# Will this change to a Trainium2 kernel pass its check?

The kernel runs 3 model parts in a row (gpt2xl, stablelm, starcoder3) on the 8 cores of one Trainium2 chip. It is written with Tile and Bass and kept as a source tree under src/, which a build step joins into one file. The check builds it, runs it in the instruction-level simulator with the race detector on, and compares the outputs with a reference. The source before the change passes.

## The change

~~~diff
--- a/src/schedule.py
+++ b/src/schedule.py
@@ -1,5 +1,5 @@
 from concourse import mybir
-from src.common import consts, exchange
+from src.common import consts, exchange, warm
 from src.common.lines import section
 from src.common.stream import tiled
 from src.gpt2xl import attention, down, exchanges, finish, front, head24, loads, norm2, pads, project, up, vectors
@@ -88,6 +88,7 @@
     block(m, x, 5, low)
 def ahead(m, x):
     with section(m, "ahead") as s:
+        weights(m, s, [(m.wo3, "starcoder3_w_o")])
         wide = lambda name: m.ins["starcoder3_" + name][None, :].partition_broadcast(24)
         m.stream.load(s, m.b3w, [(m.b3w[:, a:a + n], wide(name)) for a, name, n in ((0, "b_q", 384), (384, "b_k", 32), (416, "b_v", 32))])
         ready = ahead2.hidden(m, s, m.bank[4:7])
@@ -96,64 +97,56 @@
     with section(m, "ahead_b") as s:
         ahead2.down(m, s, 1, m.bank[1:3], ready)
     enter3.gather_parts(m, x, 1)
-    m.todo.add(hidden2.units(m, m.bank[5:8]))
+    m.todo.add(hidden2.units(m, m.bank[5:8]) + down2.units(m, (m.bank[7], m.bank[5], m.bank[6])))
     with section(m, "finish_b") as s:
-        m.todo.fill(s, 2)
+        m.todo.fill(s, 3)
         finish.run(m, s, (2, 3, 4, 5), m.bank[0:4], c1.CHUNKS)
         enter3.selectors(m, s)
+        m.todo.fill(s, 4)
 def starcoder3_enter(m, x):
     down2.scatter_a(m, x)
+    exchanges.gather_rest(m, x)
     with section(m, "rows3") as s:
         mark = enter3.sums(m, s, m.bank[4])
         enter3.own_columns(m, s, mark)
-        weights(m, s, [(m.wo3, "starcoder3_w_o")], m.pe.mark())
         m.stream.load(s, m.bo3w, [(m.bo3w, m.ins["starcoder3_b_o"][None, :].partition_broadcast(24))])
         m.todo.fill(s)
         mark = enter3.centre(m, s, enter3.spread(m, s, mark, m.bank[0]), m.bank[0])
         m.todo.fill(s)
         project3.run(m, s, enter3.turn(m, s, mark, m.bank[1]), m.bank[2])
     project3.scatter(m, x)
-    exchanges.gather_rest(m, x)
+    exchanges.store_y0(m)
     with section(m, "wait3") as s:
-        m.todo.fill(s, 5)
+        m.todo.fill(s, 6)
+        m.todo.flush(s)
+    assert not m.todo.units
+    for n in range(2):
+        down2.scatter_b(m, x, n)
 def starcoder3_attend(m, x):
-    todo, past, new = m.todo, m.bank[1:3], m.bank[3]
+    past, new = m.bank[1:3], m.bank[3]
     with section(m, "scores3") as s:
-        turned = rotary3.key(m, s)
-        q = rotary3.query(m, s, m.bank[0])
-        views, marks = scores3.past_scores(m, s, q, past)
-        todo.fill(s)
-        new_mark = scores3.new_scores(m, s, rotary3.key_columns(m, s, m.bank[4], turned), new)
-        todo.fill(s)
-        todo.flush(s)
-        m.sp.wait(new_mark)
-    assert not todo.units
-    exchanges.store_y0(m)
-    todo.add(down2.units(m, m.bank[5:8]))
-    with section(m, "values3") as s:
         m.act.tick(m.nc.scalar.activation(m.warm, m.minus_half, mybir.ActivationFunctionType.Exp))
         s.last(m.act, m.warm, m.minus_half)
+        turned = rotary3.key(m, s)
+        views, marks = scores3.past_scores(m, s, rotary3.query(m, s, m.bank[0]), past)
+        new_mark = scores3.new_scores(m, s, rotary3.key_columns(m, s, m.bank[4], turned), new)
+        m.sp.wait(new_mark)
+    exchanges.store_rest(m)
+    with section(m, "values3") as s:
         mark = scores3.minus_max(m, s, views, marks, new_mark, new, past, m.bank[0])
-        todo.fill(s)
         marks = scores3.exponentials(m, s, views, mark, new, past)
-        todo.fill(s)
-        values3.run(m, s, marks, m.bank[4], m.bank[0])
+        values3.run(m, s, marks, m.bank[4], m.bank[5])
     values3.gather(m, x)
-    for n in range(2):
-        with section(m, f"down2_{n}") as s:
-            todo.fill(s, 2 * n)
-            todo.flush(s)
-        down2.scatter_b(m, x, n)
+    with section(m, "finish2") as s:
+        down2.finish(m, s, m.bank[0])
+        warm.keep(m, s, m.bank[7], 8)
+    down2.send(m, x)
 def starcoder3_leave(m, x):
     with section(m, "output3") as s:
-        output3.run(m, s, m.bank[4])
+        output3.run(m, s, m.bank[6])
     output3.gather(m, x)
-    with section(m, "finish2") as s:
-        down2.finish(m, s, m.bank[0])
-    down2.send(m, x)
-    exchanges.store_rest(m)
+    down2.store(m)
     output3.store(m)
-    down2.store(m)
 def phase(m, sems, outs, *stages):
     with exchange.opened(m, outs, sems) as cc:
         x = exchange.Phase(m, cc)
@@ -171,5 +164,5 @@
     phase(m, 3, m.h2T, gpt2xl_middle)
     gpt2xl_up(m)
     phase(m, 13, [*m.recv, m.h1T, m.y0all, m.p16, m.p8], gpt2xl_down, ahead)
-    phase(m, 11, [m.recvA, m.recvB, m.q72, m.kn, m.vn, m.mixall, m.y0rest, m.y1a, m.y1b, m.y2], starcoder3_enter, starcoder3_attend, starcoder3_leave)
+    phase(m, 12, [m.recvA, m.recvB, m.q72, m.kn, m.vn, m.mixall, m.y0rest, m.y1a, m.y1b, m.y2], starcoder3_enter, starcoder3_attend, starcoder3_leave)
 
--- a/src/stablelm/ahead.py
+++ b/src/stablelm/ahead.py
@@ -35,6 +35,5 @@
               for a in (1024 * n, 1024 * n + 512)]
     outs, mark = gemm.beside(m, s, c.NA, 512, banks, chains, ready[0], later={3: ready[1]})
     for g, line in enumerate((m.dve, m.act)):
-        a = 1024 * n + 512 * g
-        flip.copied(m, s, line, m.partA[:, a:a + 512], outs[g], mark, banks[g])
+        flip.copied(m, s, line, m.partA[n][:, 512 * g:512 * g + 512], outs[g], mark, banks[g])
 
--- a/src/stablelm/down.py
+++ b/src/stablelm/down.py
@@ -27,7 +27,8 @@
 def units(m, banks):
     return [partial(chunk, m, n, banks[n % len(banks)]) for n in range(4)]
 def scatter_a(m, x):
-    x.scatter(m.recvA, m.partA, "R (S a) n -> S (R a) n")
+    for n in range(2):
+        x.scatter(m.recvA[:, 1024 * n:1024 * n + 1024], m.partA[n], "R (S a) n -> S (R a) n")
 def scatter_b(m, x, n):
     x.scatter(m.recvB[:, 1024 * n:1024 * n + 1024], m.part2[n], "R (S a) n -> S (R a) n")
 def finish(m, s, bank):
--- a/src/stablelm/hidden.py
+++ b/src/stablelm/hidden.py
@@ -5,12 +5,12 @@
 from src.stablelm import config as c
 ACT = mybir.ActivationFunctionType
 ALU = mybir.AluOpType
-def gate_weights(m, s, *after):
+def gate_weights(m, s):
+    m.stream.load(s, m.wg, tiled(m.wg, m.ins["stablelm_w_gate"][:, 0:640]))
+def up_weights(m, s):
     g, u = m.ins["stablelm_w_gate"], m.ins["stablelm_w_up"]
-    m.stream.load(s, m.wg, tiled(m.wg, g[:, 0:640]), *after)
+    m.stream.load(s, m.wu, tiled(m.wu, u[:, 0:640]))
     m.stream.load(s, m.wgu, tiled(m.wgu[:, :, 0:64], g[:, 640:704]) + tiled(m.wgu[:, :, 64:128], u[:, 640:704]))
-def up_weights(m, s):
-    m.stream.load(s, m.wu, tiled(m.wu, m.ins["stablelm_w_up"][:, 0:640]))
 def units(m, banks):
     chains = [(f, up) for f in range(c.FT) for up in (False, True)][:2 * c.FT - 1]
     return [partial(chain, m, f, up, banks[n % len(banks)]) for n, (f, up) in enumerate(chains)]
--- a/src/stablelm/plan.py
+++ b/src/stablelm/plan.py
@@ -13,7 +13,7 @@
     m.h1T = p("h1T", "F", 11136, [128, 16, 256])
     m.siluA = p("siluA", "F", 3072, [128, c.FT, c.NA], F32)
     m.hidA = p("hidA", "B", 41504, [128, c.FT, c.NA])
-    m.partA = p("partA", "F", 0, [64, c.D])
+    m.partA = [p(f"partA{n}", "F", 2048 * n, [64, c.D // 2]) for n in range(2)]
     m.recvA = p("recvA", "F", 4736, [64, c.D])
     m.hid2 = p("hid2", "G", 0, [128, c.FT, c.NB])
     m.silu = [p(f"silu{i}", "G", 1536 + 512 * i, [128, c.NB], F32) for i in range(2)]
--- a/src/starcoder3/enter.py
+++ b/src/starcoder3/enter.py
@@ -4,9 +4,8 @@
 from src.starcoder3 import config as c
 ALU = mybir.AluOpType
 def gather_parts(m, x, n):
-    cols = slice(1024 * n, 1024 * n + 1024)
-    x.gather(m.p16[:, cols], m.partA[1:33:2, cols], "R p n -> S (R p) n")
-    x.gather(m.p8[64 * n:64 * n + 64, :], m.partA[33:49:2, cols], "R p n -> S (R p) n")
+    x.gather(m.p16[:, 1024 * n:1024 * n + 1024], m.partA[n][1:33:2, :], "R p n -> S (R p) n")
+    x.gather(m.p8[64 * n:64 * n + 64, :], m.partA[n][33:49:2, :], "R p n -> S (R p) n")
 def selectors(m, s):
     src = m.ident.rearrange("p (g t) -> p g t", g=4).unsqueeze(2).to_broadcast([128, 4, 4, 32])
     mark = m.dve.tick(m.nc.vector.tensor_copy(m.spread.rearrange("p g (h t) -> p g h t", h=4), src))
~~~

## Review

The diff moves the m.todo fills, adds down2.units to the hidden2.units backlog in the ahead phase and lets them share m.bank[5:8]. The first question is where todo, its fill and flush, and the functions named units are defined, and which other lines of src use them.

~~~text
$ grep -rnE 'todo|def units|def fill|def flush|import .*[Bb]acklog|class Backlog' src
src/schedule.py:99:    m.todo.add(hidden2.units(m, m.bank[5:8]))
src/schedule.py:101:        m.todo.fill(s, 2)
src/schedule.py:111:        m.todo.fill(s)
src/schedule.py:113:        m.todo.fill(s)
src/schedule.py:118:        m.todo.fill(s, 5)
src/schedule.py:120:    todo, past, new = m.todo, m.bank[1:3], m.bank[3]
src/schedule.py:125:        todo.fill(s)
src/schedule.py:127:        todo.fill(s)
src/schedule.py:128:        todo.flush(s)
src/schedule.py:130:    assert not todo.units
src/schedule.py:132:    todo.add(down2.units(m, m.bank[5:8]))
src/schedule.py:137:        todo.fill(s)
src/schedule.py:139:        todo.fill(s)
src/schedule.py:144:            todo.fill(s, 2 * n)
src/schedule.py:145:            todo.flush(s)
src/common/backlog.py:2:class Backlog:
src/common/backlog.py:7:    def fill(self, s, n=1):
src/common/backlog.py:12:    def flush(self, s):
src/common/lines.py:27:    def fill(self, done):
src/common/tables.py:2:from src.common.backlog import Backlog
src/common/tables.py:16:    m.silu_free, m.silu_ready, m.todo = [(), ()], [None, None], Backlog()
src/build.py:25:    out, todo = set(), list(nodes)
src/build.py:26:    while todo:
src/build.py:27:        n = todo.pop()
src/build.py:33:            todo += [x for x in ast.walk(n) if isinstance(x, ast.NamedExpr)]
src/build.py:39:            todo += ast.iter_child_nodes(n)
src/gpt2xl/scores.py:14:    nc, todo, mark, mx = m.nc, pieces(half), None, m.mx[slot % 2]
src/gpt2xl/scores.py:15:    for used, (i, kh, n, col) in list(enumerate(todo))[3 * part:3 * part + 3]:
src/gpt2xl/loads.py:7:    todo = []
src/gpt2xl/loads.py:10:        todo += tiled(dst[:, :, at:at + n], m.ins["gpt2xl_" + name][:, cols])
src/gpt2xl/loads.py:11:    return m.stream.load(s, dst, todo)
src/stablelm/down.py:27:def units(m, banks):
src/stablelm/hidden.py:14:def units(m, banks):
~~~

The grep placed Backlog in src/common/backlog.py line 2, held as m.todo at tables.py line 16, and units at hidden.py line 14 and down.py line 27. This read opens hidden.py: which tiles, banks and marks does each chain write or wait for?

~~~text
$ cat -n src/stablelm/hidden.py | sed -n '1,60p'
1	from functools import partial
2	from concourse import mybir
3	from src.common import gemm
4	from src.common.stream import tiled
5	from src.stablelm import config as c
6	ACT = mybir.ActivationFunctionType
7	ALU = mybir.AluOpType
8	def gate_weights(m, s, *after):
9	    g, u = m.ins["stablelm_w_gate"], m.ins["stablelm_w_up"]
10	    m.stream.load(s, m.wg, tiled(m.wg, g[:, 0:640]), *after)
11	    m.stream.load(s, m.wgu, tiled(m.wgu[:, :, 0:64], g[:, 640:704]) + tiled(m.wgu[:, :, 64:128], u[:, 640:704]))
12	def up_weights(m, s):
13	    m.stream.load(s, m.wu, tiled(m.wu, m.ins["stablelm_w_up"][:, 0:640]))
14	def units(m, banks):
15	    chains = [(f, up) for f in range(c.FT) for up in (False, True)][:2 * c.FT - 1]
16	    return [partial(chain, m, f, up, banks[n % len(banks)]) for n, (f, up) in enumerate(chains)]
17	def chain(m, f, up, bank, s):
18	    w, cols = (m.wgu, slice(0, 128)) if f == 5 else (m.wu if up else m.wg, slice(128 * f, 128 * f + 128))
19	    ps, tmp, r = bank.f32[:, 0:c.NB], m.silu[f % 2], c.frows(f)
20	    mark = gemm.chain(m, s, ps, bank, [(w[:, k, cols], m.h1T[:, 4:12, 16 * k:16 * k + 16]) for k in range(c.KT)])
21	    def follow(s):
22	        if not up:
23	            m.act.wait(mark, *m.silu_free[f % 2])
24	            m.silu_ready[f % 2] = m.act.tick(m.nc.scalar.activation(tmp[0:r, :], ps[0:r, :], ACT.Silu))
25	            bank.freed = (m.silu_ready[f % 2],)
26	            s.last(m.act, bank.f32, tmp)
27	        if up or f == 5:
28	            m.dve.wait(mark, m.silu_ready[f % 2])
29	            for here, there in ((slice(0, 64), slice(64, 128)), (slice(64, 128), slice(0, 64))):
30	                inst = m.nc.vector.tensor_tensor(m.hid2[0:r, f, there], tmp[0:r, here], ps[128 - r:128, here], ALU.mult)
31	            d = m.dve.tick(inst)
32	            bank.freed, m.silu_free[f % 2] = (d,), (d,)
33	            s.last(m.dve, bank.f32, tmp, m.hid2)
34	    return follow
~~~

The same grep placed the second units function at down.py line 27, which the diff now adds to the backlog with the bank tuple m.bank[7], m.bank[5], m.bank[6]. What does chunk write and on which engine, what does it wait for, and what do finish, send and store touch?

~~~text
$ cat -n src/stablelm/down.py | sed -n '1,70p'
1	from functools import partial
2	import ml_dtypes
3	import numpy as np
4	from concourse import bass, mybir
5	from src.common import flip, gemm
6	from src.common.consts import rows_of
7	from src.stablelm import config as c
8	ALU = mybir.AluOpType
9	OWN = slice(64, 96)
10	def load_selectors(m, s):
11	    table = np.zeros((8, 32, c.NA + c.NB), np.float32)
12	    for r in range(8):
13	        for a in range(16):
14	            table[r, a, 16 * r + a if r < 4 else 64 + 16 * r + a] = 1
15	            if r < 4:
16	                table[r, 16 + a, 64 + 16 * r + a] = 1
17	    t = m.nc.inline_tensor(table.astype(ml_dtypes.bfloat16), "t_selectors")
18	    m.stream.load(s, m.sel, [(m.sel[OWN, :], t[bass.ds(m.pid, 1)].rearrange("r p n -> (r p) n"))])
19	def residual(m, cols, a):
20	    sel, y, cut = m.sel[OWN, cols], m.y0[OWN, :], min(512, c.DIN - a)
21	    return [(sel, y[:, a:a + cut], 0)] + ([(sel, y[:, 0:512 - cut], cut)] if cut < 512 else [])
22	def chunk(m, n, bank, s):
23	    a, ps = 512 * n, bank.f32[:, 0:512]
24	    pairs = [(m.hid2[0:c.frows(f), f, :], m.wd2[0:c.frows(f), f, a:a + 512], 0) for f in range(c.FT)]
25	    mark = gemm.chain(m, s, ps, bank, pairs + residual(m, slice(64, 192), a))
26	    return lambda s: flip.copied(m, s, (m.dve, m.act)[n % 2], m.part2[n // 2][:, a % 1024:a % 1024 + 512], ps, mark, bank)
27	def units(m, banks):
28	    return [partial(chunk, m, n, banks[n % len(banks)]) for n in range(4)]
29	def scatter_a(m, x):
30	    x.scatter(m.recvA, m.partA, "R (S a) n -> S (R a) n")
31	def scatter_b(m, x, n):
32	    x.scatter(m.recvB[:, 1024 * n:1024 * n + 1024], m.part2[n], "R (S a) n -> S (R a) n")
33	def finish(m, s, bank):
34	    m.pe.wait(*bank.freed)
35	    for k, (lhsT, src) in enumerate(((m.pick8[0:64, 16:48], m.recvA), (rows_of(m, 8, 32), m.recvB))):
36	        for g in range(4):
37	            inst = m.nc.tensor.matmul(bank.f32[32 * g:32 * g + 32, :], lhsT, src[:, 512 * g:512 * g + 512], start=not k, stop=k == 1,
38	                                      tile_position=(0, 32 * g))
39	    mark = m.pe.tick(inst)
40	    s.last(m.pe, m.pick, m.pick8, m.recvA, m.recvB, bank.f32)
41	    marks = [flip.copied(m, s, (m.dve, m.act)[g % 2], m.y1[:, 512 * g:512 * g + 512], bank.f32[32 * g:32 * g + 24, :], mark, bank)
42	             for g in range(4)]
43	    bank.freed = tuple(marks)
44	def send(m, x):
45	    for dst, rows in ((m.y1a, slice(0, 8)), (m.y1b, slice(8, 24))):
46	        x.gather(dst, m.y1[rows, :], "R a n -> S (R a) n")
47	def store(m):
48	    for to, src in ((0, m.y1a), (64, m.y1b[64:128, :]), (128, m.y1b[0:64, :])):
49	        m.nc.sync.dma_start(m.outs[1][to:to + 64, :], src, cond=m.pid == 0, max_dma_last_dim=2048)
~~~

The same grep placed class Backlog at backlog.py line 2, with fill at line 7 and flush at line 12. How many units does one fill take, and what does flush do when the last unit ran in an earlier section?

~~~text
$ cat -n src/common/backlog.py | sed -n '1,20p'
1	from collections import deque
2	class Backlog:
3	    def __init__(self):
4	        self.units, self.late = deque(), None
5	    def add(self, units):
6	        self.units += units
7	    def fill(self, s, n=1):
8	        for _ in range(min(n, len(self.units))):
9	            follow = self.units.popleft()(s)
10	            self.flush(s)
11	            self.late = follow
12	    def flush(self, s):
13	        if self.late:
14	            self.late(s)
15	        self.late = None
~~~

The three reads answered: fill at backlog.py line 9 starts a unit before line 10 runs the previous follow, so chunk's matmuls on hid2 (down.py lines 24-25) are issued before the last hidden follow writes hid2[:, 5] (hidden.py line 30). The hazards are that read, shared banks, partA offsets, the wo3 placement and the semaphore count. Does the PE wait of gemm.chain cover hid2?

~~~text
$ cat -n src/common/gemm.py | sed -n '1,45p'
1	from concourse import mybir
2	def chain(m, s, out, bank, pairs, *ready):
3	    m.pe.wait(*ready, *bank.freed)
4	    n = len(pairs)
5	    for k, (lhsT, rhs, *at) in enumerate(pairs):
6	        to = out[:, at[0]:at[0] + rhs.shape[-1]] if at else out
7	        inst = m.nc.tensor.matmul(to, lhsT, rhs, start=k == 0, stop=k == n - 1)
8	    mark = m.pe.tick(inst)
9	    _listed(m, s, [bank], pairs)
10	    return mark
11	def _listed(m, s, banks, pairs):
12	    seen = set()
13	    for t in (*(bank.f32 for bank in banks), *(t for pair in pairs for t in pair[:2])):
14	        if t.tensor.name not in seen:
15	            seen.add(t.tensor.name)
16	            s.last(m.pe, t)
17	def twins(m, s, rows, cols, bank, pairs, *ready, later=None):
18	    parts = [bank.f32[a:a + rows, 0:cols] for a in (0, 64)]
19	    m.pe.wait(*ready, *bank.freed)
20	    n = len(pairs)
21	    for k, (lhsT, rhs) in enumerate(pairs):
22	        m.pe.wait((later or {}).get(k))
23	        inst = m.nc.tensor.matmul(parts[k % 2], lhsT, rhs, start=k < 2, stop=k >= n - 2, tile_position=(0, 64 * (k % 2)))
24	    mark = m.pe.tick(inst)
25	    _listed(m, s, [bank], pairs)
26	    return parts, mark
27	def beside(m, s, rows, cols, banks, chains, *ready, later=None):
28	    outs = [bank.f32[a:a + rows, 0:cols] for bank, a in zip(banks, (0, 64))]
29	    m.pe.wait(*ready, *banks[0].freed, *banks[1].freed)
30	    for k in range(max(map(len, chains))):
31	        m.pe.wait((later or {}).get(k))
32	        for g in range(2):
33	            for lhsT, rhs, *at in chains[g][k:k + 1]:
34	                a = at[0] if at else 0
35	                inst = m.nc.tensor.matmul(outs[g][:, a:a + rhs.shape[-1]], lhsT, rhs, start=k == 0, stop=k == len(chains[g]) - 1,
36	                                          tile_position=(lhsT.start_partition(), 64 * g))
37	    mark = m.pe.tick(inst)
38	    _listed(m, s, banks, [*chains[0], *chains[1]])
39	    return outs, mark
40	def summed(m, s, out, low, high, tmp, mark, bank):
41	    m.act.wait(mark)
42	    a = m.act.tick(m.nc.scalar.copy(tmp, low))
43	    m.dve.wait(a)
44	    d = m.dve.tick(m.nc.vector.tensor_tensor(out, tmp, high, mybir.AluOpType.add))
45	    bank.freed = (a, d)
~~~

The PE wait at gemm.py line 3 takes only ready and bank.freed, and chunk passes no ready, so hid2 has no wait of its own there. Since schedule.py takes section from src.common.lines, that file is read next: do section entry, wait, tick and last order accesses inside one section, or only at its edges?

~~~text
$ cat -n src/common/lines.py | sed -n '1,80p'
1	from contextlib import contextmanager
2	class Line:
3	    def __init__(self, m, name, engine, step=1):
4	        self.name, self.e, self.sem, self.step = name, engine, m.tc.alloc_semaphore("line_" + name), step
5	        self.n, self.seen, self.part = 0, {}, None
6	    def tick(self, inst):
7	        inst.then_inc(self.sem, self.step)
8	        self.n += self.step
9	        return self, self.n, self.part
10	    def wait(self, *marks):
11	        for mark in marks:
12	            if mark is None or mark[2] != self.part or self.seen.get(mark[0].name, 0) >= mark[1]:
13	                continue
14	            self.seen[mark[0].name] = mark[1]
15	            self.e.wait_ge(mark[0].sem, mark[1])
16	    def mark(self):
17	        return self, self.n, self.part
18	    def settle(self):
19	        self.wait(self.mark())
20	class Section:
21	    def __init__(self, m, serial):
22	        self.m, self.ends, self.serial = m, {}, serial
23	    def last(self, line, *tensors):
24	        for t in tensors:
25	            name = t.tensor.name
26	            self.ends.setdefault(name, [self.m.arena.whole[name], {}])[1][line.name] = (line, line.n)
27	    def fill(self, done):
28	        for t, by in self.ends.values():
29	            for line, n in by.values():
30	                done.setdefault((line.sem, n), []).append(t)
31	        for line in self.m.lines:
32	            if line.n:
33	                done.setdefault((line.sem, line.n), [])
34	@contextmanager
35	def section(m, name):
36	    done, s = {}, Section(m, m.sections)
37	    m.sections += 1
38	    for line in m.lines:
39	        line.n, line.seen, line.part = 0, {}, s.serial
40	    with m.tc.tile_critical(name=name, done=done):
41	        yield s
42	        s.fill(done)
43	def make(m):
44	    nc = m.nc
45	    m.sections = 0
46	    m.pe, m.act, m.dve, m.pool, m.sp = (
47	        Line(m, n, e) for n, e in (("pe", nc.tensor), ("act", nc.scalar), ("dve", nc.vector), ("pool", nc.gpsimd), ("sp", nc.sync)))
48	    m.lines = [m.pe, m.act, m.dve, m.pool, m.sp]
~~~

lines.py line 40 makes each section a tile_critical, and line 12 drops marks of other sections; in wait3 the PE line's wait before chunk 0 is for the silu mark of unit 8 on m.bank[7], so the kernel gives chunk 0 no wait for hid2[:, 4] and hid2[:, 5]. From that, what does lib say of the race detector and of unwritten reads?

~~~text
$ grep -rnE '[Uu]ninit|[Rr]ace.?(detect|cond|check)|detect_race|happens.before|vector.clock|unwritten|stale' lib/concourse
(library or docs, not printed)
~~~

The listing was cut at 40 of 251 lines and shows detect_race_conditions on by default in bass.py and no refusal of stale reads, so which report comes first stays open. The diff also loads m.wo3 already in ahead: where are wo3, wg, wu, wgu, hid2, part2, silu and wd2 placed, and who shares their bytes?

~~~text
$ grep -rnE 'wo3|"(wg|wu|wgu|wd2|hid2|part2|y0|sel|y1|wd|w3|recvB|h1T|siluA|hidA)"|f"(silu|part2)|def (p|place|put)\(|hidden2\.|up_weights|gate_weights|down2\.' src
src/starcoder3/output.py:10:    pairs = [(one, m.x3own), (one, m.bo3w)] + [(m.mixc[:, h, :], m.wo3[:, h, :]) for h in range(24)]
src/starcoder3/plan.py:3:def place(m):
src/starcoder3/plan.py:8:    m.w3 = p("w3", "B", 0, [128, c.KT, 448])
src/starcoder3/plan.py:13:    m.wo3 = p("wo3", "B", 21504, [128, c.KT, 384])
src/schedule.py:50:        hidden2.gate_weights(m, s)
src/schedule.py:61:        hidden2.up_weights(m, s)
src/schedule.py:76:    block(m, x, 1, low, lambda s: down2.load_selectors(m, s))
src/schedule.py:99:    m.todo.add(hidden2.units(m, m.bank[5:8]))
src/schedule.py:105:    down2.scatter_a(m, x)
src/schedule.py:109:        weights(m, s, [(m.wo3, "starcoder3_w_o")], m.pe.mark())
src/schedule.py:132:    todo.add(down2.units(m, m.bank[5:8]))
src/schedule.py:146:        down2.scatter_b(m, x, n)
src/schedule.py:152:        down2.finish(m, s, m.bank[0])
src/schedule.py:153:    down2.send(m, x)
src/schedule.py:156:    down2.store(m)
src/common/arena.py:28:    def place(self, name, zone, at, shape, dtype=BF16):
src/common/tables.py:3:def place(m):
src/build.py:181:    def place(name):
src/gpt2xl/config.py:12:def place(b):
src/gpt2xl/plan.py:3:def place(m):
src/stablelm/plan.py:3:def place(m):
src/stablelm/plan.py:5:    m.wg = p("wg", "C", 0, [128, c.KT, 640])
src/stablelm/plan.py:6:    m.wu = p("wu", "C", 20480, [128, c.KT, 640])
src/stablelm/plan.py:7:    m.wgu = p("wgu", "C", 40960, [128, c.KT, 128])
src/stablelm/plan.py:8:    m.wd2 = p("wd2", "A", 0, [128, c.FT, c.D])
src/stablelm/plan.py:9:    m.sel = p("sel", "G", 14976, [96, c.NA + c.NB])
src/stablelm/plan.py:13:    m.h1T = p("h1T", "F", 11136, [128, 16, 256])
src/stablelm/plan.py:14:    m.siluA = p("siluA", "F", 3072, [128, c.FT, c.NA], F32)
src/stablelm/plan.py:15:    m.hidA = p("hidA", "B", 41504, [128, c.FT, c.NA])
src/stablelm/plan.py:18:    m.hid2 = p("hid2", "G", 0, [128, c.FT, c.NB])
src/stablelm/plan.py:19:    m.silu = [p(f"silu{i}", "G", 1536 + 512 * i, [128, c.NB], F32) for i in range(2)]
src/stablelm/plan.py:20:    m.part2 = [p(f"part2{n}", "B", 2048 * n, [128, 1024]) for n in range(2)]
src/stablelm/plan.py:21:    m.recvB = p("recvB", "G", 2560, [128, c.D])
src/stablelm/hidden.py:8:def gate_weights(m, s, *after):
src/stablelm/hidden.py:12:def up_weights(m, s):
~~~

plan.py puts hid2 in zone G at 0, recvB in G at 2560, part2 in B at 0 and 2048, w3 in B at 0 and wo3 in B at 21504. Since the diff moves the scatter into recvB before scores3, part2 before it, and wo3 before finish_b: which other tiles lie in zones B and G?

~~~text
$ grep -rnE '"(B|G|F)", *[0-9a-zA-Z]|for [a-z], .*in .*"(B|G)"|[("]zone|freed = ' src
src/starcoder3/values.py:12:    total.freed = (rs,)
src/starcoder3/values.py:22:    mix.freed = (mark,)
src/starcoder3/constants.py:28:    bank.freed = (m.dve.tick(m.nc.vector.tensor_copy(m.gb3, ps)),)
src/starcoder3/plan.py:8:    m.w3 = p("w3", "B", 0, [128, c.KT, 448])
src/starcoder3/plan.py:9:    m.w3s = p("w3s", "F", 0, [128, 2, c.KT, 32])
src/starcoder3/plan.py:10:    m.b3w = p("b3w", "B", 42272, [24, 448])
src/starcoder3/plan.py:13:    m.wo3 = p("wo3", "B", 21504, [128, c.KT, 384])
src/starcoder3/plan.py:30:    m.h3T = p("h3T", "B", 39936, [128, c.KT, 24])
src/starcoder3/enter.py:30:    bank.freed = (a, d)
src/starcoder3/enter.py:48:    bank.freed = (mark,)
src/starcoder3/enter.py:71:    bank.freed = (mark,)
src/starcoder3/scores.py:45:    turn.freed = (mark,)
src/starcoder3/scores.py:58:        past[i].freed = (out[-1],)
src/starcoder3/scores.py:62:    new.freed = (out[-1],)
src/starcoder3/rotary.py:24:    bank.freed = (mark,)
src/starcoder3/rotary.py:40:    bank.freed = (mark,)
src/common/flip.py:34:            bank.freed = (marks[line.name],)
src/common/flip.py:40:    bank.freed = (mark,)
src/common/arena.py:20:        self.freed = ()
src/common/gemm.py:45:    bank.freed = (a, d)
src/common/consts.py:30:    bank.freed = (mark,)
src/gpt2xl/project.py:30:        bank.freed = (mark,)
src/gpt2xl/head24.py:19:    bank.freed = (mark,)
src/gpt2xl/head24.py:61:        banks[n].freed = (marks[-1],)
src/gpt2xl/head24.py:80:        bank.freed = (exps[-1],)
src/gpt2xl/head24.py:88:    banks[4].freed = (m.dve.tick(nc.vector.tensor_scalar(m.mix24, ps[:, 0:64], m.rinv24, None, ALU.mult)),)
src/gpt2xl/plan.py:13:    m.xhat = [p(f"centred{i}", "F", 3072 + 3200 * i, [128, c.D]) for i in range(3)]
src/gpt2xl/plan.py:14:    m.PT = [p(f"PT{i}", "F", 7680 + 4608 * i, [128, 6, c.HALF]) for i in range(2)]
src/gpt2xl/plan.py:15:    m.mix = [p(f"mix{h}", "F", 16896 + 1536 * h, [128, 3, 192]) for h in range(2)]
src/gpt2xl/plan.py:16:    m.mixown = p("mixown", "F", 0, [96, 8, 192])
src/gpt2xl/plan.py:17:    m.mixT = p("mixT", "F", 4096, [128, c.KT, 96])
src/gpt2xl/plan.py:18:    m.xhat2 = p("xhat2", "F", 7680, [96, c.D])
src/gpt2xl/plan.py:19:    m.h2own = p("h2own", "F", 10880, [128, 2, c.KT, 48])
src/gpt2xl/plan.py:20:    m.part = [p(f"part{i}", "F", 4736 + 3200 * i, [128, c.D]) for i in range(2)]
src/gpt2xl/plan.py:21:    m.QT = [p(f"QT{h}", "G", 2304 * h, [128, c.SLOTS, c.HALF]) for h in range(2)]
src/gpt2xl/plan.py:22:    m.KTr = [p(f"KTr{h}", "G", 4608 + 2304 * h, [128, c.SLOTS, c.HALF]) for h in range(2)]
src/gpt2xl/plan.py:23:    m.V = p("V", "G", 9216, [128, c.BLOCKS, c.SLOTS, 65])
src/gpt2xl/plan.py:24:    m.hid = [p(f"hid{h}", "G", 5376 * h, [128, 6, c.HALF]) for h in range(2)]
src/gpt2xl/plan.py:25:    m.hid6 = [p(f"hid6{h}", "G", 5376 * h + 4608, [128, c.HALF]) for h in range(2)]
src/gpt2xl/plan.py:26:    m.y0 = p("y0own", "G", 10752, [96, c.D])
(70 lines in all)
~~~

The lines show G holding gpt2xl tiles and y0own at 10752, and w3s at 0 in F, where the diff places the first half of partA too; the list stops at 40 of 70, so later G tenants against recvB remain open. Since chunk 0 reads hid2 unguarded, what do the docs say on how a run reports races and reads of unwritten memory?

~~~text
$ grep -rnE '[Rr]ace|[Uu]ninitiali[sz]ed|never written|unwritten|[Pp]oison' docs
(library or docs, not printed)
~~~

The matches mixed in the word trace and gave no answer, but docs/SKILL.md line 168 pointed to programming-models/02-tile.md for kernels that compile without a message but race. For chunk 0 reading hid2 inside wait3: what do the docs there say of races, unordered access and unwritten reads in critical sections?

~~~text
$ grep -rnE '\b[Rr]aces?\b|\braced|\b[Uu]ninitiali|unwritten|never wr|not written|\bNaN|orders? nothing|inside a critical' docs/trainium-docs/programming-models
(library or docs, not printed)
~~~

The matched lines do not say whether a race or an unwritten read would be reported first. The placement hazard is still open: from m.wo3 and m.w3 in starcoder3/plan.py, which tiles there lie in G against recvB at 2560, or in B against part2?

~~~text
$ cat -n src/starcoder3/plan.py | sed -n '1,50p'
1	from src.common.arena import BF16, F32
2	from src.starcoder3 import config as c
3	def place(m):
4	    p = m.arena.place
5	    m.KT3 = p("KT3", "A", 24576, [128, c.PAIRS, c.NJ, 128])
6	    m.Kn = p("Kn", "E", 0, [128, c.PAIRS, c.NJ, 128])
7	    m.V3 = p("V3", "E", 0, [128, c.PAIRS, c.NJ, 128])
8	    m.w3 = p("w3", "B", 0, [128, c.KT, 448])
9	    m.w3s = p("w3s", "F", 0, [128, 2, c.KT, 32])
10	    m.b3w = p("b3w", "B", 42272, [24, 448])
11	    m.p16 = p("p16", "D", 0, [128, c.DIN])
12	    m.p8 = p("p8", "D", 4096, [128, c.DIN // 2])
13	    m.wo3 = p("wo3", "B", 21504, [128, c.KT, 384])
14	    m.gb3 = p("gb3", "K", 1408, [128, 12, 4])
15	    m.stage3 = p("stage3", "H", 1024, [12, 512])
16	    m.pick8 = p("pick8", "K", 3808, [128, 48])
17	    enter(m, p)
18	    attention(m, p)
19	def enter(m, p):
20	    m.x3w = m.nc.dram_tensor("x3w", [c.T, c.D], BF16)[:, :]
21	    m.arena.whole[m.x3w.tensor.name] = m.x3w
22	    m.y3 = p("y3", "D", 0, [24, 384])
23	    m.x3own = p("x3own", "D", 1024, [24, 384])
24	    m.gained3 = p("gained3", "D", 4096, [128, c.KT, 24], F32)
25	    m.x3 = p("x3", "D", 16640, [128, 512])
26	    m.xhat3 = p("xhat3", "D", 17664, [128, 512])
27	    m.spread = p("spread", "D", 10496, [128, 4, 128], F32)
28	    m.st3 = p("st3", "K", 1952, [128, 6], F32)
29	    m.mv3 = p("mv3", "K", 2272, [128, 4], F32)
30	    m.h3T = p("h3T", "B", 39936, [128, c.KT, 24])
31	    m.q3 = p("q3", "D", 8192, [24, 448], F32)
32	    m.q3low = p("q3low", "H", 3712, [24, 448], F32)
33	def attention(m, p):
34	    m.y2 = p("y2", "E", 0, [24, 8, 384])
35	    m.y3low = p("y3low", "H", 3712, [24, 384], F32)
36	    m.mixc = p("mixc", "D", 18432, [128, 24, 24])
37	    m.q72 = p("q72", "H", 0, [72, 128], F32)
38	    m.kn = p("kn", "H", 512, [3, 256], F32)
39	    m.vn = p("vn", "H", 1536, [3, 256], F32)
40	    m.mixall = p("mixall", "H", 2560, [128, 8, 72])
41	    m.vnb = p("vnb", "D", 12544, [3, 256])
42	    m.turn = [p(f"turn{i}", "D", 13056 + 512 * i, [72, 128], F32) for i in range(2)]
43	    m.turn += [p(f"turn{i}", "D", i * 1024, [3, 256], F32) for i in (2, 3)]
44	    m.qr = p("qr", "D", 14080, [72, 128])
45	    m.kr = p("kr", "D", 14336, [3, 256])
46	    m.qT3 = p("qT3", "D", 14848, [128, 72])
47	    m.kT3 = p("kT3", "D", 15008, [128, 2, 3])
48	    m.mx3 = [p(f"mx3{i}", "D", 15040 + 160 * i, [128, 72]) for i in range(3)]
49	    m.snb = p("snb", "D", 15520, [3, 72])
50	    m.diag = p("diag", "D", 15680, [72, 72])
~~~

The read showed no starcoder3 tile in zone G, and in B w3 at 0, wo3 at 21504, h3T at 39936 and b3w at 42272, so no printed starcoder3 tile meets recvB; zone B tenants from gpt2xl stay open. The missing wait on hid2 in wait3 weighs most. Does the check report it?

## Verdict

1. The change queues hidden2 and down2 units together. With c.FT likely 6 (f == 5 is the last case), there are 11 hidden units and 4 chunks; fills of 3+4 and 1+1 start units 0-8, so wait3 starts units 9-14.
2. backlog.py lines 9-10 start a unit before the previous follow. Chunk 0's matmuls therefore precede the follow of unit 10, which writes hid2[:, 5] (hidden.py line 30).
3. Before, schedule.py line 128 flushed inside scores3 and chunks ran from values3 on, so a section edge ordered hid2. Now writer and reader share tile_critical wait3 (lines.py line 40).
4. chunk passes no ready mark (down.py line 25); gemm.py line 3 waits for bank.freed alone. Chunk 0 uses m.bank[7], freed by the ACT silu of unit 8. Unit 9's DVE write of hid2[:, 4] frees m.bank[5], unit 10's frees m.bank[6]; chunks 1 and 2 wait for those, chunk 0 does not. PE reads hid2[:, 4] and hid2[:, 5] unordered with DVE: this should fire.
5. partA keeps offsets 0 and 2048. recvB meets no printed starcoder3 tile in G; part2 meets w3, read likely by project3 in the earlier section.
6. Open: gpt2xl tenants of B against the earlier wo3 load, the count of 12 phase semaphores, warm.keep. A report of an unwritten hid2[:, 5] is possible, but the unordered hid2[:, 4] is read first, so a data race is likeliest.

Forecast: data race.

## The check

~~~text
tile_stack_gpt2xl_stablelm_starcoder3.py: 46 modules, 1798 lines
E   concourse.bass_interp.WorkerRaceCondition: Worker process crashed during simulation: 1 (exit code 1), 2 (exit code 1), 3 (exit code 1), 4 (exit code 1), 5 (exit code 1), 6 (exit code 1), 7 (exit code 1), 8 (exit code 1)
E   Worker 1 raised bass_rust.RaceCondition: Single-core race (core 0)
E   READ(timed_kernel/hid2_207) without proper synchronization with prior op WRITE(timed_kernel/hid2_207) which is DVE instruction #241, but this READ is only synchronized with DVE instructions through #239.
E   Prior Instruction I-3390 : DVE TensorTensor wait:S[line_pe]>=195 out=[dt.bfloat16@timed_kernel/hid2_207_set+576:[[768, 128], [1, 64]]] in=[dt.float32@timed_kernel/silu0_208_set:[[128, 128], [1, 64]], dt.float32@bank5_set:[[512, 128], [1, 64]]] op=AluOpType.mult  layer=timed_kernel
E   Current Instruction I-3397 :  PE Matmult out=[dt.float32@bank7_set:[[512, 128], [1, 512]]] in=[dt.bfloat16@timed_kernel/wd2_195_set+8192:[[12288, 128], [1, 512]], dt.bfloat16@timed_kernel/hid2_207_set+512:[[768, 128], [1, 128]]] start_tensor_calc=False stop_tensor_calc=False tile_size=(128, 128) tile_position=(0, 0)  layer=timed_kernel
E   Prior WRITE AP: PhysicalAccessPattern(ap=[[768, 128], [1, 64]], offset=576, dtype=dt.bfloat16, dynamic_ap_info=None, memref='timed_kernel/hid2_207', memsetref='timed_kernel/hid2_207_set', shape_register=None, bass_ap=None)
E   Current READ AP: PhysicalAccessPattern(ap=[[768, 128], [1, 128]], offset=512, dtype=dt.bfloat16, dynamic_ap_info=None, memref='timed_kernel/hid2_207', memsetref='timed_kernel/hid2_207_set', shape_register=None, bass_ap=None)
E   Shadow view of prior WRITE:2077
E   Shadow view of current READ:570
E   Prior Instruction Traceback:
E     File "test_sim_stack_gpt2xl_stablelm_starcoder3.py", line 1161, in test_tile_stack_gpt2xl_stablelm_starcoder3
E       _rtest()
E     File "test_sim_stack_gpt2xl_stablelm_starcoder3.py", line 867, in test_tile_stack_gpt2xl_stablelm_starcoder3
E       _ret = tile_stack_gpt2xl_stablelm_starcoder3_kernel(tc, ins, outs)
E     File "src/main.py:30, in tile_stack_gpt2xl_stablelm_starcoder3_kernel
E       schedule__run(m)
E     File "src/schedule.py:167, in schedule__run
E       schedule__phase(m, 12, [m.recvA, m.recvB, m.q72, m.kn, m.vn, m.mixall, m.y0rest, m.y1a, m.y1b, m.y2], schedule__starcoder3_enter, schedule__starcoder3_attend, schedule__starcoder3_leave)
E     File "src/schedule.py:154, in schedule__phase
E       stage(m, x)
E     File "src/schedule.py:120, in schedule__starcoder3_enter
E       m.todo.fill(s, 6)
E     File "src/common/backlog.py:10, in fill
E       self.flush(s)
E     File "src/common/backlog.py:14, in flush
E       self.late(s)
E     File "src/stablelm/hidden.py:30, in follow
E       inst = m.nc.vector.tensor_tensor(m.hid2[0:r, f, there], tmp[0:r, here], ps[128 - r:128, here], stablelm_hidden__ALU.mult)
E   Current Instruction Traceback:
E     File "test_sim_stack_gpt2xl_stablelm_starcoder3.py", line 1161, in test_tile_stack_gpt2xl_stablelm_starcoder3
E       _rtest()
E     File "test_sim_stack_gpt2xl_stablelm_starcoder3.py", line 867, in test_tile_stack_gpt2xl_stablelm_starcoder3
E       _ret = tile_stack_gpt2xl_stablelm_starcoder3_kernel(tc, ins, outs)
E     File "src/main.py:30, in tile_stack_gpt2xl_stablelm_starcoder3_kernel
E       schedule__run(m)
E     File "src/schedule.py:167, in schedule__run
E       schedule__phase(m, 12, [m.recvA, m.recvB, m.q72, m.kn, m.vn, m.mixall, m.y0rest, m.y1a, m.y1b, m.y2], schedule__starcoder3_enter, schedule__starcoder3_attend, schedule__starcoder3_leave)
E     File "src/schedule.py:154, in schedule__phase
E       stage(m, x)
E     File "src/schedule.py:120, in schedule__starcoder3_enter
...
E     File "src/common/gemm.py:7, in common_gemm__chain
E       inst = m.nc.tensor.matmul(to, lhsT, rhs, start=k == 0, stop=k == n - 1)
E   caused by RuntimeError: in instruction I-3397: OpDebugInfo(OpDebugInfoData { op_name: None, tensorizer_id: None, filename: Some("tile_stack_gpt2xl_stablelm_starcoder3.py"), lineno: Some(414), bass_funcname: Some("common_gemm__chain"), kernel_name: Some("test_tile_stack_gpt2xl_stablelm_starcoder3:timed_kernel"), 
E   (The other workers' errors are in this exception's `raised`, and on stderr.)
1 failed
~~~

## Finding the cause

The run raised RaceCondition: PE matmul I-3397 reads hid2 at offset 512 while DVE I-3390 writes offset 576, synchronized only through DVE #239, not #241. The message names one pair. From those names, does check.log list the same pair for the other workers, or another race besides it?

~~~text
$ grep -rnE 'raised |READ\(|WRITE\(|Current Instruction I|Prior Instruction I|Semaphore|uninitialized' check.log
607:E   Worker 1 raised bass_rust.RaceCondition: Single-core race (core 0)
608:E   READ(timed_kernel/hid2_207) without proper synchronization with prior op WRITE(timed_kernel/hid2_207) which is DVE instruction #241, but this READ is only synchronized with DVE instructions through #239.
610:E   Prior Instruction I-3390 : DVE TensorTensor wait:S[line_pe]>=195 out=[dt.bfloat16@timed_kernel/hid2_207_set+576:[[768, 128], [1, 64]]] in=[dt.float32@timed_kernel/silu0_208_set:[[128, 128], [1, 64]], dt.float32@bank5_set:[[512, 128], [1, 64]]] op=AluOpType.mult  layer=timed_kernel
611:E   Current Instruction I-3397 :  PE Matmult out=[dt.float32@bank7_set:[[512, 128], [1, 512]]] in=[dt.bfloat16@timed_kernel/wd2_195_set+8192:[[12288, 128], [1, 512]], dt.bfloat16@timed_kernel/hid2_207_set+512:[[768, 128], [1, 128]]] start_tensor_calc=False stop_tensor_calc=False tile_size=(128, 128) tile_position=(
~~~

The four printed lines of check.log show the one hid2 pair, raised by Worker 1, and no other race. The fix depends on which unit writes the last column block: how many hidden units does the config give, and where are silu_free and hid2 used?

~~~text
$ grep -rnE 'FT\b|def frows|silu_free|silu_ready|m\.hid2\b' src
src/common/tables.py:16:    m.silu_free, m.silu_ready, m.todo = [(), ()], [None, None], Backlog()
src/gpt2xl/config.py:7:FT = 7
src/gpt2xl/config.py:16:def frows(f):
src/gpt2xl/up.py:17:    for group in ((0, 1, 2, 3), (4, 5, 6)) if not half else [(f,) for f in range(c.FT)]:
src/gpt2xl/up.py:21:                bank = banks[(c.FT * half + f) % len(banks)]
src/gpt2xl/up.py:34:            leave(m, s, half, f, banks[(c.FT * half + f) % len(banks)], marks[f])
src/stablelm/down.py:24:    pairs = [(m.hid2[0:c.frows(f), f, :], m.wd2[0:c.frows(f), f, a:a + 512], 0) for f in range(c.FT)]
src/stablelm/config.py:5:FT = 6
src/stablelm/config.py:9:def frows(f):
src/stablelm/plan.py:8:    m.wd2 = p("wd2", "A", 0, [128, c.FT, c.D])
src/stablelm/plan.py:14:    m.siluA = p("siluA", "F", 3072, [128, c.FT, c.NA], F32)
src/stablelm/plan.py:15:    m.hidA = p("hidA", "B", 41504, [128, c.FT, c.NA])
src/stablelm/plan.py:18:    m.hid2 = p("hid2", "G", 0, [128, c.FT, c.NB])
src/stablelm/ahead.py:34:    chains = [[(m.hidA[0:c.frows(f), f, :], m.wd2[0:c.frows(f), f, a:a + 512], 0) for f in range(c.FT)] + residual(m, slice(0, 64), a)
src/stablelm/hidden.py:15:    chains = [(f, up) for f in range(c.FT) for up in (False, True)][:2 * c.FT - 1]
src/stablelm/hidden.py:23:            m.act.wait(mark, *m.silu_free[f % 2])
src/stablelm/hidden.py:24:            m.silu_ready[f % 2] = m.act.tick(m.nc.scalar.activation(tmp[0:r, :], ps[0:r, :], ACT.Silu))
src/stablelm/hidden.py:25:            bank.freed = (m.silu_ready[f % 2],)
src/stablelm/hidden.py:28:            m.dve.wait(mark, m.silu_ready[f % 2])
src/stablelm/hidden.py:30:                inst = m.nc.vector.tensor_tensor(m.hid2[0:r, f, there], tmp[0:r, here], ps[128 - r:128, here], ALU.mult)
src/stablelm/hidden.py:32:            bank.freed, m.silu_free[f % 2] = (d,), (d,)
src/stablelm/hidden.py:33:            s.last(m.dve, bank.f32, tmp, m.hid2)
~~~

The change to src/schedule.py set the fill counts from finish_b to wait3, and the traceback named line 120. In the source as it now stands, which lines start the units and flush them?

~~~text
$ cat -n src/schedule.py | sed -n '86,150p'
86	    exchanges.send_y0(m, x)
87	    block(m, x, 4, high, lambda s: project3.key_value_weights(m, s))
88	    block(m, x, 5, low)
89	def ahead(m, x):
90	    with section(m, "ahead") as s:
91	        weights(m, s, [(m.wo3, "starcoder3_w_o")])
92	        wide = lambda name: m.ins["starcoder3_" + name][None, :].partition_broadcast(24)
93	        m.stream.load(s, m.b3w, [(m.b3w[:, a:a + n], wide(name)) for a, name, n in ((0, "b_q", 384), (384, "b_k", 32), (416, "b_v", 32))])
94	        ready = ahead2.hidden(m, s, m.bank[4:7])
95	        ahead2.down(m, s, 0, (m.bank[7], m.bank[0]), ready)
96	    enter3.gather_parts(m, x, 0)
97	    with section(m, "ahead_b") as s:
98	        ahead2.down(m, s, 1, m.bank[1:3], ready)
99	    enter3.gather_parts(m, x, 1)
100	    m.todo.add(hidden2.units(m, m.bank[5:8]) + down2.units(m, (m.bank[7], m.bank[5], m.bank[6])))
101	    with section(m, "finish_b") as s:
102	        m.todo.fill(s, 3)
103	        finish.run(m, s, (2, 3, 4, 5), m.bank[0:4], c1.CHUNKS)
104	        enter3.selectors(m, s)
105	        m.todo.fill(s, 4)
106	def starcoder3_enter(m, x):
107	    down2.scatter_a(m, x)
108	    exchanges.gather_rest(m, x)
109	    with section(m, "rows3") as s:
110	        mark = enter3.sums(m, s, m.bank[4])
111	        enter3.own_columns(m, s, mark)
112	        m.stream.load(s, m.bo3w, [(m.bo3w, m.ins["starcoder3_b_o"][None, :].partition_broadcast(24))])
113	        m.todo.fill(s)
114	        mark = enter3.centre(m, s, enter3.spread(m, s, mark, m.bank[0]), m.bank[0])
115	        m.todo.fill(s)
116	        project3.run(m, s, enter3.turn(m, s, mark, m.bank[1]), m.bank[2])
117	    project3.scatter(m, x)
118	    exchanges.store_y0(m)
119	    with section(m, "wait3") as s:
120	        m.todo.fill(s, 6)
121	        m.todo.flush(s)
122	    assert not m.todo.units
123	    for n in range(2):
124	        down2.scatter_b(m, x, n)
125	def starcoder3_attend(m, x):
126	    past, new = m.bank[1:3], m.bank[3]
127	    with section(m, "scores3") as s:
128	        m.act.tick(m.nc.scalar.activation(m.warm, m.minus_half, mybir.ActivationFunctionType.Exp))
129	        s.last(m.act, m.warm, m.minus_half)
130	        turned = rotary3.key(m, s)
131	        views, marks = scores3.past_scores(m, s, rotary3.query(m, s, m.bank[0]), past)
132	        new_mark = scores3.new_scores(m, s, rotary3.key_columns(m, s, m.bank[4], turned), new)
133	        m.sp.wait(new_mark)
134	    exchanges.store_rest(m)
135	    with section(m, "values3") as s:
136	        mark = scores3.minus_max(m, s, views, marks, new_mark, new, past, m.bank[0])
137	        marks = scores3.exponentials(m, s, views, mark, new, past)
138	        values3.run(m, s, marks, m.bank[4], m.bank[5])
139	    values3.gather(m, x)
140	    with section(m, "finish2") as s:
141	        down2.finish(m, s, m.bank[0])
142	        warm.keep(m, s, m.bank[7], 8)
143	    down2.send(m, x)
144	def starcoder3_leave(m, x):
145	    with section(m, "output3") as s:
146	        output3.run(m, s, m.bank[6])
147	    output3.gather(m, x)
148	    down2.store(m)
149	    output3.store(m)
150	def phase(m, sems, outs, *stages):
~~~

The reads showed FT = 6, so 2*6-1 = 11 hidden units, the last with f = 5, and schedule.py line 120 starts units 9 to 14 with the flush at line 121. silu_free[1] then holds unit 10's DVE mark.

RaceCondition names a PE matmul reading hid2[:, 4] (offset 512 = 4*128) against the DVE multiply of hidden.py line 30 writing offset 576, ordered through DVE #239, not #241. Since schedule.py line 100 queues the down2 chunks behind the 11 hidden units, line 120 starts units 9 and 10 and the four chunks in one critical section, wait3. Chunk 0 waits only for m.bank[7].freed, the ACT mark of unit 8, so unit 9's DVE write is not covered. backlog.py lines 9-10 also issue chunk 0's matmuls before the follow of unit 10, which writes hid2[:, 5]. Earlier the flush and the edge between scores3 and values3 ordered both. The cure runs that follow before chunk 0, and makes chunk wait for its mark, which as the later count on the DVE line covers unit 9.

~~~diff
--- a/src/schedule.py
+++ b/src/schedule.py
@@ -117,7 +117,9 @@
     project3.scatter(m, x)
     exchanges.store_y0(m)
     with section(m, "wait3") as s:
-        m.todo.fill(s, 6)
+        m.todo.fill(s, 2)
+        m.todo.flush(s)
+        m.todo.fill(s, 4)
         m.todo.flush(s)
     assert not m.todo.units
     for n in range(2):
--- a/src/stablelm/down.py
+++ b/src/stablelm/down.py
@@ -22,7 +22,7 @@
 def chunk(m, n, bank, s):
     a, ps = 512 * n, bank.f32[:, 0:512]
     pairs = [(m.hid2[0:c.frows(f), f, :], m.wd2[0:c.frows(f), f, a:a + 512], 0) for f in range(c.FT)]
-    mark = gemm.chain(m, s, ps, bank, pairs + residual(m, slice(64, 192), a))
+    mark = gemm.chain(m, s, ps, bank, pairs + residual(m, slice(64, 192), a), *m.silu_free[(c.FT - 1) % 2])
     return lambda s: flip.copied(m, s, (m.dve, m.act)[n % 2], m.part2[n // 2][:, a % 1024:a % 1024 + 512], ps, mark, bank)
 def units(m, banks):
     return [partial(chunk, m, n, banks[n % len(banks)]) for n in range(4)]
~~~

The hid2 race should disappear, because PE waits for unit 10's DVE mark before chunk 0 and every hidden follow is issued by then. The check likely passes; the remaining risk is a separate fault in the parts of the change not read, such as the phase semaphores or warm.keep.

~~~text
tile_stack_gpt2xl_stablelm_starcoder3.py: 46 modules, 1800 lines
Relative error of output 0 in the simulator: 3.959e-03
Relative error of output 1 in the simulator: 5.808e-03
Relative error of output 2 in the simulator: 6.412e-03
1 passed
~~~

The fix was run again with one part left out at a time (lines of the changed kernel):
- src/schedule.py:120: needed; without it: E   concourse.bass_interp.WorkerRaceCondition: Worker process crashed during simulation: 1 (exit code 1), 2 (exit code 1), 3 (exit code 1), 4 (exit code 1), 5 (exit code 1), 6 (exit code 1), 7 (exit c
- src/stablelm/down.py:25: needed; without it: E   concourse.bass_interp.WorkerRaceCondition: Worker process crashed during simulation: 1 (exit code 1), 2 (exit code 1), 3 (exit code 1), 4 (exit code 1), 5 (exit code 1), 6 (exit code 1), 7 (exit c

## Why

In src/schedule.py the change queues the down2 chunks behind the 11 hidden2 units, so wait3 starts the last two hidden units and all four chunks. Backlog.fill issues a unit before the previous follow, and chunk 0 waited on m.bank[7].freed, unit 8's ACT mark. The run raised RaceCondition: PE reads hid2 at offset 512, ordered through DVE #239, while DVE #241 wrote offset 576. The printed messages name the hid2[:, 4] pair alone; the early read of hid2[:, 5] follows from backlog.py. With the early flush and the wait on silu_free the check passed; leaving out either gave WorkerRaceCondition, its tile cut off in the print. In these runs, chunks passed when the last hidden follow was issued first and a section edge or PE wait on its DVE mark ordered the read, and failed otherwise.

Read before the verdict: src/stablelm/hidden.py:1-60, src/stablelm/down.py:1-70, src/common/backlog.py:1-20, src/common/gemm.py:1-45, src/common/lines.py:1-80, src/starcoder3/plan.py:1-50.
